# Will this change to a Trainium2 kernel pass its check?

The kernel runs 3 model parts in a row (sdxl, openelm, qwen317) on the 8 cores of one Trainium2 chip. It is written with Tile and Bass and kept as a source tree under src/, which a build step joins into one file. The check builds it, runs it in the instruction-level simulator with the race detector on, and compares the outputs with a reference. The source before the change passes.

## The change

~~~diff
--- a/src/common/consts.py
+++ b/src/common/consts.py
@@ -1,23 +1,27 @@
 from src.common.arena import F32, BF16
 from src.common.kernel import Alu
-VECTORS = {}
-ROWS = 0
-for _name, _n in (("sdxl_g_a", 10), ("sdxl_b_a", 10), ("sdxl_g_c", 10), ("sdxl_b_c", 10), ("sdxl_g_m", 10), ("sdxl_b_m", 10),
-                  ("sdxl_b_gate", 5), ("sdxl_b_up", 5), ("openelm_g_a", 12), ("openelm_g_m", 12), ("qwen317_g_m", 16)):
-    VECTORS[_name] = (ROWS, _n)
-    ROWS += _n
+GROUPS = ((("sdxl_g_a", 10), ("sdxl_b_a", 10)),
+          (("sdxl_g_c", 10), ("sdxl_b_c", 10), ("sdxl_g_m", 10), ("sdxl_b_m", 10), ("sdxl_b_gate", 5), ("sdxl_b_up", 5),
+           ("openelm_g_a", 12), ("openelm_g_m", 12), ("qwen317_g_m", 16)))
+VECTORS, ROWS = {}, [0, 0]
+for _g, _names in enumerate(GROUPS):
+    for _name, _n in _names:
+        VECTORS[_name] = (_g, ROWS[_g], _n)
+        ROWS[_g] += _n
 REGIONS = [
     ("ident", 130048, [128, 128], BF16, "setup", "end"),
     ("pair2", 130560, [128, 128], F32, "setup", "end"),
     ("pair4", 131072, [128, 128], F32, "setup", "end"),
-    ("vecs", 131584, [128, 128], F32, "s_self", "end"),
-    ("vstage", 132096, [128, 128], BF16, "setup", "s_self"),
+    ("vecs0", 131584, [128, 20], F32, "s_self", "s_self"),
+    ("vecs1", 131680, [128, 90], F32, "s_rows", "end"),
+    ("vstage0", 132096, [128, 128], BF16, "setup", "s_self"),
+    ("vstage1", 206720, [128, 128], BF16, "setup", "s_rows"),
     ("epsc", 211904, [128, 2], F32, "setup", "end"),
     ("identf", 211968, [128, 128], F32, "setup", "end"),
 ]
 def make(k):
     t, pool = k.t, k.pool
-    identf, pair2, pair4 = t["identf"], t["pair2"], t["pair4"]
+    identf = t["identf"]
     k.eps = {}
     for i, e in enumerate((1e-5, 1e-6)):
         k.eps[e] = t["epsc"][:, i:i + 1]
@@ -38,23 +42,25 @@
     pool.tensor_copy(t["permE"][:, :].rearrange("p (q m t) -> p q m t", q=4, m=2), identf[:, :].rearrange("p (m q t) -> p q m t", m=2, q=4))
     pool.memset(t["permQ"][:, :], 0.0)
     pool.tensor_copy(t["permQ"][:, :].rearrange("p (q m t) -> p q m t", q=4, m=2)[:, :, 0], identf[:, 0:64].rearrange("p (q t) -> p q t", q=4))
-def small_loads(k):
-    out = []
-    for name, (row, n) in VECTORS.items():
+def small_loads(k, group):
+    out, stage = [], k.t[f"vstage{group}"]
+    for name, (g, row, n) in VECTORS.items():
+        if g != group:
+            continue
         src = k.ins[name].rearrange("(k p) -> k p", p=128)
         if name.startswith("openelm"):
             src = k.ins[name].rearrange("(q j p) -> j q p", p=128, j=3)
-        out.append((k.t["vstage"], k.t["vstage"][row:row + n, :], src))
+        out.append((stage, stage[row:row + n, :], src))
     return out
-def turn_vectors(s):
-    t, n = s.k.t, ROWS
-    ps = s.k.pair[3][:, 1, :].bitcast(BF16)
-    m = s.pe.did(s.pe.eng.transpose(ps[:, 0:n], t["vstage"][0:n, :], t["ident"][0:n, 0:n]))
+def turn_vectors(s, group, bank):
+    t, n = s.k.t, ROWS[group]
+    ps = bank.bitcast(BF16)
+    m = s.pe.did(s.pe.eng.transpose(ps[:, 0:n], t[f"vstage{group}"][0:n, :], t["ident"][0:n, 0:n]))
     def copy():
         s.dve.wait(s.pe, m)
-        return s.dve.did(s.dve.eng.tensor_copy(t["vecs"][:, 0:n], ps[:, 0:n]))
+        return s.dve.did(s.dve.eng.tensor_copy(t[f"vecs{group}"][:, 0:n], ps[:, 0:n]))
     return copy
 def vec(k, name, i=0, n=1):
-    row, _ = VECTORS[name]
-    return k.t["vecs"][:, row + i:row + i + n]
+    group, row, _ = VECTORS[name]
+    return k.t[f"vecs{group}"][:, row + i:row + i + n]
 
--- a/src/common/setup.py
+++ b/src/common/setup.py
@@ -1,21 +1,23 @@
 import concourse.bass as bass
 from src.common import consts
-def small_loads(k):
+def own_rows(k):
     t, ins, pid = k.t, k.ins, k.pid
-    out = consts.small_loads(k)
-    own = lambda ap, pattern, **n: ap.rearrange(pattern, **n)[bass.ds(pid, 1)]
+    out = []
     for c in range(2):
         for h in range(2):
             p0 = 64 * c + 32 * h
             out.append((t["xr"], t["xr"][p0:p0 + 32, :], ins["sdxl_x"][bass.ds(pid * 32 + 256 * h, 32), 640 * c:640 * c + 640]))
-        for i, n in enumerate(("sdxl_b_o", "sdxl_b_co", "sdxl_b_down")):
+    for i, n in enumerate(("sdxl_b_o", "sdxl_b_co", "sdxl_b_down")):
+        for c in range(2):
             out.append((t["bias3"], t["bias3"][64 * c:64 * c + 64, i, :], ins[n][640 * c:640 * c + 640].unsqueeze(0).broadcast_to([64, 640])))
     return out
+def burst(k, name, eng, loads):
+    sem = k.tc.alloc_semaphore(name)
+    tensors = {id(t): t for t, _, _ in loads}
+    with k.tc.tile_critical(name=name, done={(sem, 16 * len(loads)): [t[:] for t in tensors.values()]}):
+        for _, part, source in loads:
+            eng.dma_start(out=part, in_=source).then_inc(sem, 16)
 def load(k, more):
-    loads = small_loads(k) + more
-    sem = k.tc.alloc_semaphore("small")
-    tensors = {id(t): t for t, _, _ in loads}
-    with k.tc.tile_critical(name="small", done={(sem, 16 * len(loads)): [t[:] for t in tensors.values()]}):
-        for _, part, source in loads:
-            k.act.dma_start(out=part, in_=source).then_inc(sem, 16)
+    burst(k, "small_act", k.act, consts.small_loads(k, 0))
+    burst(k, "small_pool", k.pool, own_rows(k) + consts.small_loads(k, 1) + more)
 
--- a/src/common/stream.py
+++ b/src/common/stream.py
@@ -5,11 +5,11 @@
     def __init__(self, k, loads):
         self.k, self.loads, self.i = k, loads, 0
         self.sems = [k.tc.alloc_semaphore(f"stream{i}") for i in range(RING)]
-    def go(self, *steps, hold=None):
+    def go(self, *steps, hold=()):
         k, done, counts = self.k, {}, [0] * RING
         with k.tc.tile_critical(name="stream_" + steps[0], done=done):
-            if hold is not None:
-                k.sp.keepalive_nop([k.sp.lower_ap(k.t[hold][:])])
+            for name in hold:
+                k.sp.keepalive_nop([k.sp.lower_ap(k.t[name][:])])
             for step in steps:
                 for tensor, part, source in self.loads[step]:
                     r = self.i % RING
@@ -19,6 +19,5 @@
                     counts[r] += 16
                     done.setdefault((self.sems[r], counts[r]), []).append(tensor[:])
                     self.i += 1
-            if hold is not None:
-                done[self.sems[r], counts[r]].append(k.t[hold][:])
+            done[self.sems[r], counts[r]].extend(k.t[name][:] for name in hold)
 
--- a/src/main.py
+++ b/src/main.py
@@ -5,7 +5,6 @@
 from src.openelm import attn as e_attn, ffn as e_ffn, hand_over, loads as e_loads, plan as e_plan, qkv as e_qkv, tables
 from src.qwen317 import ffn as q_ffn, intake as q_intake, loads as q_loads, plan as q_plan
 from src.sdxl import attn, cross_kv, ffn, intake, ln1, loads as s_loads, plan as s_plan, rows
-from src.common.exchange import all_gather
 STEPS = ["setup", "s_self", "s_ckv", "s_mix", "s_rows", "s_ag", "s_ffn", "s_rs", "e_in", "e_kv", "e_attn", "e_ag", "e_ffn", "e_rs",
          "q_in", "q_ag", "q_ffn", "q_rs", "q_sum", "end"]
 ALL8, FOUR = ("core_a", "core_b", "hbm"), ("core_a", "core_b")
@@ -26,29 +25,33 @@
     setup.load(k, tables.small_loads(k))
     consts.make(k)
     k.pool.memset(t["mixS"][:], 0.0)
+    intake.run(k)
+    consts.make_more(k)
+    tables.make(k)
     with section(k, "self") as s:
         attn.run(s, ln1.run(s))
     attn.exchange(k)
-    intake.run(k)
-    consts.make_more(k)
-    tables.make(k)
     cross_kv.run(k)
     cross_kv.exchange(k)
-    stream.go("wcq", "wco", "up", hold="mixR")
+    stream.go("wcq", "wco", "gate", hold=["mixR", "ckR", "cvR"])
     rows.run(k)
-    all_gather(k, [(t["h3R"][:], t["h3S"][:].rearrange("p k n -> p (k n)"))])
-    stream.go("down", "e_qkv", "e_wo", hold="h3R")
+    ffn.gather(k)
+    stream.go("up", "down", "e_qkv", "e_wo", hold=["h3R"])
     ffn.run(k)
     ffn.exchange(k)
     hand_over.run(k)
     e_qkv.exchange(k)
     hand_over.copy_out(k)
-    stream.go("e_up", "e_down", hold="kvR")
+    stream.go("e_up", "e_down", hold=["kvR", "y0R"])
     e_attn.run(k)
+    e_ffn.gather(k)
+    stream.go("q_up", "q_down", hold=["e_hR"])
     e_ffn.run(k)
-    stream.go("q_up", "q_down", hold="e_rsR")
+    e_ffn.exchange(k)
     q_intake.run(k)
+    q_ffn.gather(k)
     q_ffn.run(k)
+    q_ffn.exchange(k)
     q_intake.copy_out(k)
     q_ffn.finish(k)
 
--- a/src/openelm/attn.py
+++ b/src/openelm/attn.py
@@ -60,5 +60,5 @@
         s.ready(s.dve, d, t["e_hS"])
         s.finished(s.pe, *(t[x] for x in ("e_qT", "kvR", "ident", "identf", "pair4", "e_mask", "e_v", "e_P", "e_PT", "e_mT", "e_wo", "resid", "e_xn", "ste")), *k.pair)
         s.finished(s.act, *(t[x] for x in ("e_P", "e_PT", "e_mT", "e_xn", "ste", "epsc")), *k.pair)
-        s.finished(s.dve, *(t[x] for x in ("e_v", "e_P", "e_xn", "ste", "vecs", "resid")), *k.pair)
+        s.finished(s.dve, *(t[x] for x in ("e_v", "e_P", "e_xn", "ste", "vecs1", "resid")), *k.pair)
 
--- a/src/openelm/ffn.py
+++ b/src/openelm/ffn.py
@@ -41,7 +41,6 @@
         s.ready(dve, dve.n, src)
 def run(k):
     t = k.t
-    all_gather(k, [(t["e_hR"][:], t["e_hS"][:].rearrange("p k n -> p (k n)"))])
     with section(k, "openelm_ffn") as s:
         s.act.eng.preload_act_table(Act.Silu)
         banks = Banks(s)
@@ -49,6 +48,11 @@
         s.finished(s.pe, t["e_hR"], t["e_wg"], t["e_wu"], t["e_wdn"], t["e_hid"])
         s.finished(s.act, t["e_sil"], *k.pair)
         s.finished(s.dve, t["e_sil"], t["e_hid"], *k.pair)
+def gather(k):
+    t = k.t
+    all_gather(k, [(t["e_hR"][:], t["e_hS"][:].rearrange("p k n -> p (k n)"))])
+def exchange(k):
+    t = k.t
     scatter_sums(k, t["e_rsR"], [t["e_rsS0"], t["e_rsS1"]], 4)
 def finish(s):
     t, pe, dve = s.k.t, s.pe, s.dve
--- a/src/openelm/hand_over.py
+++ b/src/openelm/hand_over.py
@@ -15,7 +15,7 @@
         qkv.turn(s, qkv.rotate(s, n))
         s.finished(s.pe, *(t[x] for x in ("rsR", "identf", "ident", "permS", "pair4", "resid", "y0", "e_hT", "e_wqkv", "e_rot", "e_xn", "ste")), *k.pair)
         s.finished(s.act, *(t[x] for x in ("e_xn", "ste", "epsc", "e_q5")), *k.pair)
-        s.finished(s.dve, *(t[x] for x in ("e_xn", "ste", "vecs", "e_hT", "resid", "e_q5", "e_rot", "e_sq", "e_tmp", "e_tab", "e_qT")), *k.pair)
+        s.finished(s.dve, *(t[x] for x in ("e_xn", "ste", "vecs1", "e_hT", "resid", "e_q5", "e_rot", "e_sq", "e_tmp", "e_tab", "e_qT")), *k.pair)
         s.finished(s.pool, *(t[x] for x in ("e_q5", "e_tmp", "e_tab")))
 def copy_out(k):
     t = k.t
--- a/src/qwen317/ffn.py
+++ b/src/qwen317/ffn.py
@@ -51,15 +51,19 @@
         lane, out = (dve, act)[n % 2], t[f"q_rsS{n}"]
         lane.wait(pe, c)
         s.ready(lane, lane.did(lane.eng.tensor_copy(out[:], ps) if lane is dve else lane.eng.copy(out[:], ps)), out)
+def gather(k):
+    t = k.t
+    all_gather(k, [(t["q_hR"][:], t["q_hS"][:].rearrange("p a n -> p (a n)"))])
 def run(k):
     t = k.t
-    all_gather(k, [(t["q_hR"][:], t["q_hS"][:].rearrange("p a n -> p (a n)"))])
     with section(k, "qwen_ffn") as s:
         s.act.eng.preload_act_table(Act.Silu)
         down(s, up(s, gains(s)))
         s.finished(s.pe, t["q_hT"], t["q_wg"], t["q_wu"], t["q_hn"], t["q_hid"], t["q_wdn"], t["ident"])
-        s.finished(s.act, t["q_hR"], t["q_hT"], t["vecs"], t["q_sil"], *k.pair)
-        s.finished(s.dve, t["q_hR"], t["q_hT"], t["vecs"], t["q_sil"], t["q_hn"], t["q_hid"], *k.pair)
+        s.finished(s.act, t["q_hR"], t["q_hT"], t["vecs1"], t["q_sil"], *k.pair)
+        s.finished(s.dve, t["q_hR"], t["q_hT"], t["vecs1"], t["q_sil"], t["q_hn"], t["q_hid"], *k.pair)
+def exchange(k):
+    t = k.t
     rows = lambda n: t["q_rsR"][16 * n:16 * n + 16]
     send(k, [(rows(n), t[f"q_rsS{n}"][:], "rearrange", "R (S t) f -> S t R f", {}) for n in range(4)], [t["q_rsR"][:]])
 def finish(k):
--- a/src/sdxl/attn.py
+++ b/src/sdxl/attn.py
@@ -93,8 +93,8 @@
     heads.turn(9)
     heads.mix(4)
     s.finished(s.pe, *(t[n] for n in ("s_wq", "s_wk", "s_wv", "hT", "qT", "kT", "v", "PT", "ident")), k.pair[1], k.pair[2], k.pair[3])
-    s.finished(s.act, *(t[n] for n in ("qT", "v", "P", "PT", "mixS", "hT", "junk", "st1", "st2", "vecs", "epsc", "x1", "x3")), *k.pair)
-    s.finished(s.dve, *(t[n] for n in ("kT", "v", "P", "PT", "hT", "st1", "st2", "vecs", "x0", "x1", "x2", "x3", "xn0", "xn1", "xn2", "xn3")), *k.pair)
+    s.finished(s.act, *(t[n] for n in ("qT", "v", "P", "PT", "mixS", "hT", "junk", "st1", "st2", "vecs0", "epsc", "x1", "x3")), *k.pair)
+    s.finished(s.dve, *(t[n] for n in ("kT", "v", "P", "PT", "hT", "st1", "st2", "vecs0", "x0", "x1", "x2", "x3", "xn0", "xn1", "xn2", "xn3")), *k.pair)
 def exchange(k):
     t = k.t
     send(k, [(t["mixR"][:].rearrange("p s (r u) -> p s r u", r=8), t["mixS"][:], "rearrange", "R p S s u -> S p s R u", {})], [t["mixR"][:]])
--- a/src/sdxl/cross_kv.py
+++ b/src/sdxl/cross_kv.py
@@ -28,9 +28,10 @@
 def exchange(k):
     t = k.t
     all_gather(k, [(t["ckR"][:], t["ckvS"][:, 0:160]), (t["cvR"][:], t["ckvS"][:, 160:320])])
-def turn_keys(s, pair):
+def turn_keys(s, pair, free):
     t, pe, dve = s.k.t, s.pe, s.dve
     ck = t["ckR"][:].rearrange("p r f -> p (r f)")
+    pe.wait(dve, free)
     for part, n in ((0, 8), (1, 2)):
         ps = pair[:, part, :].bitcast(BF16).rearrange("p (k n) -> p k n", k=8)
         for i in range(n):
--- a/src/sdxl/ffn.py
+++ b/src/sdxl/ffn.py
@@ -1,29 +1,35 @@
 from src.common.banks import Banks
 from src.common.consts import vec
-from src.common.exchange import scatter_sums
+from src.common.exchange import all_gather, scatter_sums
 from src.common.kernel import Act, Alu
 from src.common.order import section
 def up(s, banks):
     t, pe, act, dve = s.k.t, s.pe, s.act, s.dve
     h3 = t["h3R"][:].rearrange("p r (k m t) -> p k m r t", k=10, m=4)
-    done = []
-    for i in range(5):
-        counts, taken = [], [banks.take(), banks.take()]
-        for (_, ps), w in zip(taken, (t["s_wg"], t["s_wu"])):
-            for kk in range(10):
-                inst = pe.eng.matmul(ps, w[:, kk, 128 * i:128 * i + 128], h3[:, kk], start=kk == 0, stop=kk == 9)
-            counts.append(pe.did(inst))
-        (gq, gp), (uq, up_) = taken
-        gel = t["gel"][:, i % 2, :]
-        act.wait(pe, counts[0])
+    gates, ups, done = {}, {}, []
+    def product(out, w, i):
+        q, ps = banks.take()
+        for kk in range(10):
+            inst = pe.eng.matmul(ps, w[:, kk, 128 * i:128 * i + 128], h3[:, kk], start=kk == 0, stop=kk == 9)
+        out[i] = q, ps, pe.did(inst)
+    def hidden(i):
+        (gq, gp, g), (uq, up_, u), gel = gates[i], ups[i], t["gel"][:, i % 2, :]
+        act.wait(pe, g)
         if i > 1:
             act.wait(dve, done[i - 2])
         a = act.did(act.eng.activation(gel, gp, Act.Gelu_apprx_tanh, bias=vec(s.k, "sdxl_b_gate", i)))
         banks.read(gq, act, a)
-        dve.wait(pe, counts[1])
+        dve.wait(pe, u)
         dve.wait(act, a)
         done.append(dve.did(dve.eng.scalar_tensor_tensor(out=t["hid"][:, i, :], in0=up_, scalar=vec(s.k, "sdxl_b_up", i), in1=gel, op0=Alu.add, op1=Alu.mult)))
         banks.read(uq, dve, done[i])
+    for i in range(3):
+        product(gates, t["s_wg"], i)
+    for i in range(5):
+        product(ups, t["s_wu"], i)
+        hidden(i)
+        if i + 3 < 5:
+            product(gates, t["s_wg"], i + 3)
     return done
 def down(s, banks, hid):
     t, pe, act, dve = s.k.t, s.pe, s.act, s.dve
@@ -50,8 +56,11 @@
         hid = up(s, banks)
         down(s, banks, hid)
         s.finished(s.pe, t["h3R"], t["s_wg"], t["s_wu"], t["s_wdn"], t["hid"])
-        s.finished(s.act, t["gel"], t["vecs"], *k.pair)
-        s.finished(s.dve, t["gel"], t["hid"], t["vecs"], *k.pair)
+        s.finished(s.act, t["gel"], t["vecs1"], *k.pair)
+        s.finished(s.dve, t["gel"], t["hid"], t["vecs1"], *k.pair)
+def gather(k):
+    t = k.t
+    all_gather(k, [(t["h3R"][:], t["h3S"][:].rearrange("p k n -> p (k n)"))])
 def exchange(k):
     scatter_sums(k, k.t["rsR"], [k.t[f"rsS{m}"] for m in range(4)], 2)
 def finish(s):
--- a/src/sdxl/ln1.py
+++ b/src/sdxl/ln1.py
@@ -51,7 +51,7 @@
 def run(s):
     n, normed = {}, {}
     s.act.eng.preload_act_table_set("natural_log_exp_and_others")
-    copy = turn_vectors(s)
+    copy = turn_vectors(s, 0, s.k.pair[3][:, 1, :])
     n[0] = stats_dve(s, 0)
     n[1] = stats_act(s, 1)
     n[2] = stats_dve(s, 2)
@@ -63,6 +63,6 @@
     normed[2] = normalize(s, 2, n[2])
     normed[3] = normalize(s, 3, n[3])
     second = turn(s, 1, normed)
-    s.finished(s.pe, *(s.k.t[f"xn{j}"] for j in range(4)), s.k.t["ident"], s.k.t["vstage"])
+    s.finished(s.pe, *(s.k.t[f"xn{j}"] for j in range(4)), s.k.t["ident"], s.k.t["vstage0"])
     return first, second
 
--- a/src/sdxl/loads.py
+++ b/src/sdxl/loads.py
@@ -16,7 +16,9 @@
     for n in ("cq", "co"):
         w = tiles(ins["sdxl_w_" + n])
         out["w" + n] = [(t["s_w" + n], t["s_w" + n][:, 5 * i:5 * i + 5, :], w[:, 5 * i:5 * i + 5, :]) for i in range(2)]
-    out["up"] = [(t["s_wg"], t["s_wg"][:], tiles(ins["sdxl_w_gate"])), (t["s_wu"], t["s_wu"][:], tiles(ins["sdxl_w_up"]))]
+    for n in ("gate", "up"):
+        dst, w = t["s_w" + n[0]], tiles(ins["sdxl_w_" + n])
+        out[n] = [(dst, dst[:, 5 * i:5 * i + 5, :], w[:, 5 * i:5 * i + 5, :]) for i in range(2)]
     out["down"] = [(t["s_wdn"], t["s_wdn"][:], tiles(ins["sdxl_w_down"]))]
     return out
 
--- a/src/sdxl/plan.py
+++ b/src/sdxl/plan.py
@@ -35,7 +35,7 @@
     ("xr", 204800, [128, 640], BF16, "setup", "s_ckv"),
     ("mem", 111360, [128, 2048], BF16, "setup", "s_ckv"),
     ("memT", 115456, [128, 16, 128], BF16, "s_ckv", "s_ckv"),
-    ("ckvS", 206080, [128, 320], BF16, "s_ckv", "s_ckv"),
+    ("ckvS", 146432, [128, 320], BF16, "s_ckv", "s_ckv"),
     ("ckT", 147456, [128, 10, 128], BF16, "s_rows", "s_rows"),
     ("c_xn", 150016, [128, 640], BF16, "s_rows", "s_rows"),
     ("h2T", 151296, [128, 10, 64], BF16, "s_rows", "s_rows"),
--- a/src/sdxl/rows.py
+++ b/src/sdxl/rows.py
@@ -1,3 +1,4 @@
+from src.common.consts import turn_vectors
 from src.common.fold import halves, layer_norm, project, turn
 from src.common.kernel import Alu
 from src.common.order import section
@@ -11,10 +12,13 @@
         parts = lambda i: 64 if i % 3 == 2 else 128
         n = project(s, k.pair[0], lambda i: t["mixR"][0:parts(i), i % 3, 64 * (i // 3):64 * (i // 3) + 64],
                     lambda i: t["s_wo"][0:parts(i), i, :], range(12), resid=t["resid"])
+        copy = turn_vectors(s, 1, k.pair[3][:, 1, :])
         n = layer_norm(s, k.pair[0], n, t["c_xn"], t["stl"], k.pair[1][:, 0, :])
+        copied = copy()
         kept = keep(s, k.pair[0], 1)
+        s.dve.wait(s.dve, copied)
         n = turn(s, t["c_xn"], n, t["h2T"], k.pair[1][:, 1, :], "sdxl_g_c", "sdxl_b_c")
-        keys = cross_kv.turn_keys(s, k.pair[3])
+        keys = cross_kv.turn_keys(s, k.pair[3], copied)
         q = cross.queries(s, n, keys)
         cross.attend(s, q, keys)
         s.pe.wait(s.dve, kept)
@@ -24,7 +28,7 @@
         n = turn(s, t["f_xn"], n, t["h3S"], k.pair[1][:, 1, :], "sdxl_g_m", "sdxl_b_m")
         s.ready(s.dve, n, t["h3S"])
         s.finished(s.pe, *(t[x] for x in ("mixR", "s_wo", "resid", "identf", "ident", "pair2", "h2T", "s_wcq", "s_wco", "ckR", "cq", "cqT", "ckT",
-                                          "cvR", "cP", "cPT", "cmT", "c_xn", "f_xn", "stl")), *k.pair)
+                                          "cvR", "cP", "cPT", "cmT", "c_xn", "f_xn", "stl", "vstage1")), *k.pair)
         s.finished(s.act, *(t[x] for x in ("cq", "stl", "epsc", "stc", "cP", "cPT", "cmT")))
-        s.finished(s.dve, *(t[x] for x in ("resid", "bias3", "vecs", "h2T", "cq", "cqT", "ckT", "stc", "stl", "cP", "cPT", "cmT", "c_xn", "f_xn")), *k.pair)
+        s.finished(s.dve, *(t[x] for x in ("resid", "bias3", "vecs1", "h2T", "cq", "cqT", "ckT", "stc", "stl", "cP", "cPT", "cmT", "c_xn", "f_xn")), *k.pair)
 
~~~

## Review

The change moves tiles, splits the small loads over two queues and reorders sections. Where does src/sdxl/plan.py place each tile and until which step?

~~~text
$ cat -n src/sdxl/plan.py | sed -n '1,54p'
1	from src.common.arena import F32, BF16
2	REGIONS = [
3	    ("s_wq", 0, [128, 10, 320], BF16, "setup", "s_self"),
4	    ("s_wk", 6400, [128, 10, 320], BF16, "setup", "s_self"),
5	    ("s_wv", 12800, [128, 10, 320], BF16, "setup", "s_self"),
6	    ("s_wckv", 19200, [128, 2, 16, 160], BF16, "setup", "s_ckv"),
7	    ("s_wo", 29440, [128, 12, 1280], BF16, "setup", "s_rows"),
8	    ("s_wcq", 60160, [128, 10, 1280], BF16, "setup", "s_rows"),
9	    ("s_wco", 85760, [128, 10, 1280], BF16, "setup", "s_rows"),
10	    ("s_wg", 0, [128, 10, 640], BF16, "s_mix", "s_ffn"),
11	    ("s_wu", 12800, [128, 10, 640], BF16, "s_mix", "s_ffn"),
12	    ("s_wdn", 111360, [128, 5, 1280], BF16, "s_ag", "s_ffn"),
13	    ("permS", 130304, [128, 128], BF16, "setup", "e_in"),
14	    ("stl", 132352, [128, 20], F32, "s_rows", "s_rows"),
15	    ("resid", 133376, [128, 640], F32, "setup", "end"),
16	    ("bias3", 135936, [128, 3, 640], BF16, "setup", "s_rows"),
17	    ("mixR", 139776, [128, 3, 256], BF16, "s_ckv", "s_rows"),
18	    ("ckR", 141312, [128, 8, 160], BF16, "s_ckv", "s_rows"),
19	    ("cvR", 143872, [128, 8, 160], BF16, "s_ckv", "s_rows"),
20	    ("h3R", 146432, [128, 8, 640], BF16, "s_ag", "s_ffn"),
21	    ("rsR", 156672, [128, 8, 640], BF16, "s_rs", "e_in"),
22	    ("y0R", 166912, [128, 8, 640], BF16, "e_kv", "q_in"),
23	    *((f"x{j}", 156672 + 2560 * j, [128, 1280], BF16, "setup", "s_self") for j in range(4)),
24	    *((f"xn{j}", 166912 + 2560 * j, [128, 1280], BF16, "s_self", "s_self") for j in range(4)),
25	    ("junk", 146432, [128, 1280], BF16, "s_self", "s_self"),
26	    ("st1", 132608, [128, 64], F32, "s_self", "s_self"),
27	    ("st2", 132864, [128, 30], F32, "s_self", "s_self"),
28	    ("hT", 177152, [128, 10, 512], BF16, "s_self", "s_self"),
29	    ("qT", 187392, [128, 3, 256], BF16, "s_self", "s_self"),
30	    ("kT", 188928, [128, 3, 512], BF16, "s_self", "s_self"),
31	    ("v", 192000, [128, 4, 320], BF16, "s_self", "s_self"),
32	    ("P", 194560, [128, 4, 512], BF16, "s_self", "s_self"),
33	    ("PT", 198656, [128, 2, 4, 256], BF16, "s_self", "s_self"),
34	    ("mixS", 202752, [128, 8, 3, 32], BF16, "setup", "s_ckv"),
35	    ("xr", 204800, [128, 640], BF16, "setup", "s_ckv"),
36	    ("mem", 111360, [128, 2048], BF16, "setup", "s_ckv"),
37	    ("memT", 115456, [128, 16, 128], BF16, "s_ckv", "s_ckv"),
38	    ("ckvS", 206080, [128, 320], BF16, "s_ckv", "s_ckv"),
39	    ("ckT", 147456, [128, 10, 128], BF16, "s_rows", "s_rows"),
40	    ("c_xn", 150016, [128, 640], BF16, "s_rows", "s_rows"),
41	    ("h2T", 151296, [128, 10, 64], BF16, "s_rows", "s_rows"),
42	    ("cq", 152576, [128, 640], BF16, "s_rows", "s_rows"),
43	    ("cqT", 153856, [128, 10, 64], BF16, "s_rows", "s_rows"),
44	    ("cmT", 155136, [128, 10, 64], BF16, "s_rows", "s_rows"),
45	    ("cP", 194560, [128, 10, 128], BF16, "s_rows", "s_rows"),
46	    ("cPT", 197120, [128, 10, 128], BF16, "s_rows", "s_rows"),
47	    ("stc", 132864, [128, 32], F32, "s_rows", "s_rows"),
48	    ("f_xn", 177152, [128, 640], BF16, "s_rows", "s_rows"),
49	    ("h3S", 178432, [128, 10, 64], BF16, "s_rows", "s_ag"),
50	    ("hid", 187392, [128, 5, 512], BF16, "s_ffn", "s_ffn"),
51	    ("gel", 192512, [128, 2, 512], BF16, "s_ffn", "s_ffn"),
52	    *((f"rsS{m}", 194560 + 2560 * m, [128, 1280], BF16, "s_ffn", "s_rs") for m in range(4)),
53	    ("y0", 204800, [128, 640], BF16, "e_in", "e_kv"),
54	]
~~~

The change gives new addresses to ckvS, vecs1 and vstage1, so the placement rule decides whether an overlap is refused. What does src/common/arena.py check when it places a tile, and in what terms are the lifetimes compared?

~~~text
$ cat -n src/common/arena.py | sed -n '1,27p'
1	from concourse import mybir
2	F32, BF16 = mybir.dt.float32, mybir.dt.bfloat16
3	SLAB = 212480
4	SIZE = {F32: 4, BF16: 2}
5	class Arena:
6	    def __init__(self, nc, steps):
7	        self.nc, self.steps, self.regions, self.at = nc, steps, [], {}
8	        slab = nc.alloc_sbuf_tensor("arena", [128, SLAB // 4], F32)
9	        self.base = nc.lookup_mloc(slab).addr
10	        self.pair = [nc.alloc_psum_tensor(f"pair{i}", [128, 2, 512], F32) for i in range(4)]
11	    def place(self, name, offset, shape, dtype, first, last):
12	        size = SIZE[dtype]
13	        for n in shape[1:]:
14	            size *= n
15	        a, b = self.steps.index(first), self.steps.index(last)
16	        assert a <= b and name not in self.at, f"{name}: {first} comes after {last}, or a name used twice"
17	        assert offset % 32 == 0 and offset + size <= SLAB, f"{name}: [{offset}, {offset + size}) does not fit"
18	        for other, lo, hi, c, d in self.regions:
19	            clash = offset < hi and lo < offset + size and a <= d and c <= b
20	            assert not clash, f"{name} and {other} share bytes while both are live"
21	        self.regions.append((name, offset, offset + size, a, b))
22	        self.at[name] = self.nc.alloc_sbuf_tensor_at(name, list(shape), dtype, offset=self.base + offset)
23	    def place_all(self, table):
24	        for row in table:
25	            self.place(*row)
26	    def __getitem__(self, name):
27	        return self.at[name]
~~~

Arena line 19 rejects shared bytes when step ranges overlap; vecs1 is 131680 plus 90*4, ending at 132040, below vstage0 at 132096. ckvS at 146432 follows junk and precedes h3R. Which plan rows place tiles by offset from setup onwards in openelm?

~~~text
$ grep -rnE '^ +\*?\(*f?"[A-Za-z0-9_{}]+", ?[0-9]+' src/openelm/plan.py
3:    ("e_wqkv", 25600, [128, 12, 1152], BF16, "s_ag", "e_in"),
4:    ("e_wo", 53248, [128, 6, 1536], BF16, "s_ag", "e_attn"),
5:    ("e_wg", 71680, [128, 12, 448], BF16, "e_kv", "e_ffn"),
6:    ("e_wu", 82432, [128, 12, 448], BF16, "e_kv", "e_ffn"),
7:    ("e_wdn", 93184, [112, 4, 1536], BF16, "e_kv", "e_ffn"),
8:    ("e_tab", 207360, [96, 4, 5, 32], F32, "s_ckv", "e_in"),
9:    ("e_mask", 209920, [128, 256], BF16, "s_ckv", "e_attn"),
10:    ("permE", 210432, [128, 128], BF16, "setup", "q_in"),
11:    ("e_cs", 210688, [96, 2, 32], BF16, "setup", "s_ckv"),
12:    ("e_g", 210816, [96, 2, 64], BF16, "setup", "s_ckv"),
13:    ("e_iq", 211072, [128, 1], F32, "setup", "s_ckv"),
14:    ("e_ik", 201728, [128, 256], F32, "s_ckv", "s_ckv"),
15:    ("kvR", 139776, [128, 3, 256], BF16, "e_kv", "e_attn"),
16:    ("e_hR", 146432, [128, 8, 384], BF16, "e_ag", "e_ffn"),
17:    ("e_rsR", 156672, [128, 8, 384], BF16, "e_rs", "q_in"),
18:    ("y1R", 166912, [128, 8, 384], BF16, "q_ag", "q_sum"),
19:    ("ste", 132352, [128, 32], F32, "e_in", "q_in"),
20:    ("e_xn", 177152, [128, 384], BF16, "e_in", "e_attn"),
21:    ("e_hT", 178176, [128, 12, 32], BF16, "e_in", "e_in"),
22:    ("e_q5", 179200, [96, 5, 64], F32, "e_in", "e_in"),
23:    ("e_tmp", 180480, [96, 4, 5, 32], F32, "e_in", "e_in"),
24:    ("e_rot", 183040, [96, 6, 64], BF16, "e_in", "e_in"),
25:    ("e_kvS", 183808, [128, 96], BF16, "e_in", "e_kv"),
26:    ("e_qT", 184064, [64, 3, 128], BF16, "e_in", "e_attn"),
27:    ("e_v", 184832, [128, 3, 2, 64], BF16, "e_attn", "e_attn"),
28:    ("e_P", 185600, [128, 3, 256], BF16, "e_attn", "e_attn"),
29:    ("e_sq", 187392, [96, 5, 64], F32, "e_in", "e_in"),
30:    ("e_PT", 187392, [128, 3, 2, 128], BF16, "e_attn", "e_attn"),
31:    ("e_mT", 188928, [128, 6, 32], BF16, "e_attn", "e_attn"),
32:    ("e_hS", 189440, [128, 12, 32], BF16, "e_attn", "e_ag"),
33:    ("e_hid", 190208, [112, 4, 256], BF16, "e_ffn", "e_ffn"),
34:    ("e_sil", 192512, [112, 2, 256], BF16, "e_ffn", "e_ffn"),
35:    *((f"e_rsS{m}", 194560 + 3072 * m, [128, 1536], BF16, "e_ffn", "e_rs") for m in range(2)),
36:    ("y1", 200704, [128, 384], BF16, "q_in", "q_ag"),
~~~

The arena compares step indexes and not real order. Hazards opened: e_ik at 201728 precedes s_self tile PT at 198656; ckvS lies under h3R. The change puts the openelm scatter behind the q_up stream and leaves the gathers and scatters in their order with the compute sections. Which semaphore and tiles does src/common/exchange.py use for all_gather, scatter_sums and send?

~~~text
$ cat -n src/common/exchange.py | sed -n '1,15p'
1	ALL = [list(range(8))]
2	def send(k, sends, acquire, stream=None):
3	    with k.tc.collective(replica_groups=ALL, shared_outs=acquire, sems=1, stream=stream) as cc:
4	        (recv,) = cc.sems
5	        inc = 0
6	        for dst, src, kind, pattern, sizes in sends:
7	            inc += cc.remote_dma_broadcast_einops(dst, src, remote_sem=recv, sizes=sizes or None, **{kind: pattern})
8	        cc.wait_inc(recv, inc, acquire=acquire)
9	def all_gather(k, pairs, stream=None):
10	    send(k, [(dst, src, "repeat", "R p f -> S p R f", {}) for dst, src in pairs], [dst for dst, _ in pairs], stream)
11	def scatter_sums(k, dst, tiles, parts):
12	    rows = 16 * parts
13	    sends = [(dst[rows * m:rows * m + rows].rearrange_multi_partition("(c t) r f -> c t r f", c=parts), src[:], "rearrange",
14	              "R (S t) (c f) -> S c t R f", dict(c=parts)) for m, src in enumerate(tiles)]
15	    send(k, sends, [dst[:]])
~~~

Exchange sends remotely in a Tile collective with one semaphore and an acquire list. The section rows now turns the second group of vectors inside pair[3] between other uses of PSUM. rows.py calls project, layer_norm, halves and turn from src/common/fold.py. Which engine reads or writes each PSUM bank and tile there, and with which waits?

~~~text
$ cat -n src/common/fold.py | sed -n '1,51p'
1	from src.common.arena import BF16
2	from src.common.consts import vec
3	from src.common.kernel import Act, Alu
4	EPS_LN, EPS_RMS = 1e-5, 1e-6
5	def halves(ap):
6	    return ap.rearrange("p (a n) -> p a n", a=2)
7	def project(s, pair, lhs, w, steps, resid=None):
8	    pe, t = s.pe, s.k.t
9	    if resid is not None:
10	        for b in range(2):
11	            pe.eng.matmul(pair[:, b, 0:320], t["identf"][:, :], resid[:, 320 * b:320 * b + 320], start=True, stop=False)
12	    for i in steps:
13	        for b in range(2):
14	            for c in range(2):
15	                col = 640 * c + 320 * b
16	                inst = pe.eng.matmul(pair[64 * c:64 * c + 64, b, 0:320], lhs(i), w(i)[:, col:col + 320],
17	                                     start=resid is None and i == steps[0], stop=i == steps[-1])
18	    return pe.did(inst)
19	def layer_norm(s, pair, n, xn, st, small):
20	    k, pe, act, dve = s.k, s.pe, s.act, s.dve
21	    bn, mom, tot = st[:, 0:12].rearrange("p (a b) -> p a b", b=6), st[:, 12:14], st[:, 14:18]
22	    dve.wait(pe, n)
23	    for b in range(2):
24	        m = dve.did(dve.eng.bn_stats(out=bn[:, b, :], in_=pair[:, b, 0:320]))
25	    dve.wait(dve, m)
26	    dve.wait(dve, dve.did(dve.eng.bn_aggr(out=mom, in_=bn)))
27	    m = dve.did(dve.eng.scalar_tensor_tensor(out=mom[:, 1:2], in0=mom[:, 0:1], scalar=mom[:, 0:1], in1=mom[:, 1:2], op0=Alu.mult, op1=Alu.add))
28	    pe.wait(dve, m)
29	    m = pe.did(pe.eng.matmul(small[:, 0:2], k.t["pair2"][:, :], mom, start=True, stop=True))
30	    dve.wait(pe, m)
31	    dve.wait(dve, dve.did(dve.eng.tensor_copy(tot[:, 0:2], small[:, 0:2])))
32	    m = dve.did(dve.eng.scalar_tensor_tensor(out=tot[:, 2:3], in0=tot[:, 0:1], scalar=tot[:, 0:1], in1=tot[:, 1:2], op0=Alu.mult, op1=Alu.subtract))
33	    act.wait(dve, m)
34	    r = tot[:, 3:4]
35	    act.wait(act, act.did(act.eng.activation(r, tot[:, 2:3], Act.Ln, scale=-1.0, bias=k.eps[EPS_LN])))
36	    m = act.did(act.eng.activation(r, r, Act.Exp, scale=-0.5))
37	    dve.wait(act, m)
38	    return dve.did(dve.eng.tensor_scalar(out=halves(xn[:]), in0=pair[:, :, 0:320], scalar1=tot[:, 0:1], scalar2=r, op0=Alu.subtract, op1=Alu.mult))
39	def turn(s, xn, n, out, bank, gain, bias):
40	    k, pe, act, dve = s.k, s.pe, s.act, s.dve
41	    ps = bank.bitcast(BF16)[:, 0:640].rearrange("p (j n) -> p j n", j=5)
42	    pe.wait(dve, n)
43	    for j in range(5):
44	        inst = pe.eng.transpose(ps[:, j, :], xn[:, 128 * j:128 * j + 128], k.t["ident"][:, :])
45	    m = pe.did(inst)
46	    dve.wait(pe, m)
47	    for c in range(2):
48	        for j in range(5):
49	            m = dve.did(dve.eng.tensor_scalar(out=out[:, 5 * c + j, :], in0=ps[:, j, 64 * c:64 * c + 64], scalar1=vec(k, gain, 5 * c + j),
50	                                              scalar2=vec(k, bias, 5 * c + j), op0=Alu.mult, op1=Alu.add))
51	    return m
~~~

The SDXL feed-forward loop is reordered by the change to start three gates before the first up product, so the take and read bookkeeping matters. How does src/common/banks.py choose the next bank, and what happens on a take whose reader was never recorded?

~~~text
$ cat -n src/common/banks.py | sed -n '1,12p'
1	class Banks:
2	    def __init__(self, s, order=range(8)):
3	        self.s, self.order, self.i, self.free = s, list(order), 0, {}
4	    def take(self):
5	        q = self.order[self.i % len(self.order)]
6	        self.i += 1
7	        if q in self.free:
8	            self.s.pe.wait(*self.free[q])
9	        return q, self.s.k.pair[q // 2][:, q % 2, :]
10	    def read(self, q, lane, n):
11	        self.free[q] = (lane, n)
12	        return lane, n
~~~

Banks.take waits for the recorded reader, and turn_keys writes both banks of pair[3] after copied. The pool queue will now load rows by pid. Which docs lines restrict a dma_start from gpsimd?

~~~text
$ grep -rnE 'def partition_id|SWDGE|[Ss]oftware DGE|swdge|gpsimd.*(dma_start|DMA queue|DMA ring)|[Pp]ool.*(descriptor|dma_start)' docs
(library or docs, not printed)
~~~

The reuse of ckvS bytes by the remotely written h3R depends on how a collective acquires its shared outputs. Which docs lines speak of shared_outs or of a send's source?

~~~text
$ grep -rnE 'ready signal|read its source|read their source|source.*(send|broadcast)|(send|broadcast).*source|entry barrier|shared_outs' docs
(library or docs, not printed)
~~~

The first docs grep pointed to docs/trainium-docs/engines/05-dma-engines.md lines 169 to 197, a count rule for semaphores that a kernel itself attaches to pool DMAs; the second, to 02-tile.md line 87, which names shared_outs. Does the rule bear on the small_pool semaphore?

~~~text
$ cat -n docs/trainium-docs/engines/05-dma-engines.md | sed -n '167,204p'
(library or docs, not printed)
~~~

Lines 180 to 189 of 05-dma-engines.md make a clear of a pool load's kernel semaphore stray if it comes after the semaphore's first counted change and before its release. How do docs describe done= semaphores, their reset, and the pool drain of a critical?

~~~text
$ grep -rnE '`?done=|done=\{|no_gpsimd_drain|gpsimd drain|inc_swdge_sem|critical.*(clear|reset|lower)|(clear|reset|lower)s?.*critical' docs/trainium-docs/programming-models/02-tile.md
(library or docs, not printed)
~~~

The grep pointed to 02-tile.md lines 118 to 160 for done=, where values count from section entry and left-out hand-placed tensors keep drains. Which duties does Tile take on for a section with done=?

~~~text
$ cat -n docs/trainium-docs/programming-models/02-tile.md | sed -n '133,164p'
(library or docs, not printed)
~~~

Lines 151 to 164 of 02-tile.md list what Tile does for a section with done=; the list of the kernel's duties and a reset outside loops were not shown. Open: y0R's writer before the hold. Which src lines name y0R, pid, ckvS or e_ik?

~~~text
$ grep -rnE 'pid\b|y0R|ckvS|e_ik|dma_start' src
src/sdxl/cross_kv.py:24:        act.did(act.eng.copy(t["ckvS"][:, :], k.pair[2][:, 0, 0:320]))
src/sdxl/cross_kv.py:26:        s.finished(act, t["memT"], t["ckvS"], k.pair[3], k.pair[2])
src/sdxl/cross_kv.py:30:    all_gather(k, [(t["ckR"][:], t["ckvS"][:, 0:160]), (t["cvR"][:], t["ckvS"][:, 160:320])])
src/sdxl/plan.py:22:    ("y0R", 166912, [128, 8, 640], BF16, "e_kv", "q_in"),
src/sdxl/plan.py:38:    ("ckvS", 206080, [128, 320], BF16, "s_ckv", "s_ckv"),
src/sdxl/loads.py:5:    half, x = k.pid % 2, ins["sdxl_x"]
src/qwen317/intake.py:34:            k.act.dma_start(out=out[q, h], in_=t["y1R"][p0:p0 + 16])
src/qwen317/ffn.py:86:        (k.sp, k.act)[q % 2].dma_start(out=out[q], in_=t["y2R"][32 * q:32 * q + 16])
src/common/stream.py:18:                    k.sp.dma_start(out=part, in_=source).then_inc(self.sems[r], 16)
src/common/setup.py:4:    t, ins, pid = k.t, k.ins, k.pid
src/common/setup.py:6:    own = lambda ap, pattern, **n: ap.rearrange(pattern, **n)[bass.ds(pid, 1)]
src/common/setup.py:10:            out.append((t["xr"], t["xr"][p0:p0 + 32, :], ins["sdxl_x"][bass.ds(pid * 32 + 256 * h, 32), 640 * c:640 * c + 640]))
src/common/setup.py:20:            k.act.dma_start(out=part, in_=source).then_inc(sem, 16)
src/common/kernel.py:15:        self.pid = tc.nc.partition_id()
src/openelm/tables.py:11:                out.append((t["e_cs"], t["e_cs"][p0:p0 + 16, i, :], ins[n][bass.ds(k.pid * 16 + 128 * h, 16), :]))
src/openelm/tables.py:18:            out.append((t["e_iq"], t["e_iq"][p0:p0 + 16, :], pos[bass.ds(k.pid * 16 + 128 * h, 16), :]))
src/openelm/tables.py:22:    pool.iota(t["e_ik"][:], pattern=[[16, 8], [128, 2], [1, 16]], base=0, channel_multiplier=0, allow_small_or_imprecise_dtypes=True)
src/openelm/tables.py:23:    pool.tensor_scalar(out=t["e_mask"][:], in0=t["e_ik"][:], scalar1=t["e_iq"][:, 0:1], scalar2=-1e30, op0=Alu.is_gt, op1=Alu.mult)
src/openelm/hand_over.py:22:    all_gather(k, [(t["y0R"][:], t["y0"][:])], "outputs")
src/openelm/hand_over.py:27:            k.act.dma_start(out=out[c, h], in_=t["y0R"][p0:p0 + 32])
src/openelm/plan.py:14:    ("e_ik", 201728, [128, 256], F32, "s_ckv", "s_ckv"),
~~~

The grep showed y0R gathered at hand_over.py line 22, ahead of the e_up stream; the engines where pid is valid were not shown. Pool pid, the pool semaphore's reset and the send-source rule stay open. Does the changed kernel pass?

## Verdict

1. The change splits vectors and small loads, puts most of the small loads on pool, advances intake and tables, moves ckvS, widens holds and reorders gate and up products.
2. Vectors: fold.py line 49 reads them on DVE; the new DVE wait on copied precedes that turn. turn_keys makes PE wait for copied before overwriting pair[3]. vstage1 is in PE's finished list. Closed.
3. Bytes: vecs1 ends at 131680+90*4=132040, below vstage0 at 132096. vstage1 starts at 206720, after xr and y0 end at 204800+1280=206080, and ends at 206976, below e_tab at 207360. Closed by arena.py line 19 and the sdxl and openelm plans.
4. e_ik (201728), written on pool at tables.py line 22, is now used before PT (198656 to 202752). By 02-tile.md line 154, tensors that alloc_sbuf_tensor_at placed on shared bytes under different names are aliases, and Tile orders accesses to them outside a done= body and at its edges. Closed.
5. Banks: banks.py lines 7 and 8 wait for the recorded reader. Up 3 and up 4 retake banks 0 and 1 after hidden 0 and 1. Closed.
6. Holds: y0R is gathered at hand_over.py line 22 before its stream; e_hR is gathered before its stream. No deadlock cycle was found.
7. ckvS (146432) now lies under h3R. Whether peers' writes into h3R come after the send's read of ckvS was not shown. Open, likely covered.
8. Weightiest: a semaphore that the kernel itself attaches to pool DMAs may take no stray change until it is released (05-dma-engines.md lines 171 to 181). small_pool has one incrementing queue; Tile's final reset and pool's pid were not read. Open, likely harmless. The kernel likely passes.

Forecast: passes.

## The check

~~~text
tile_stack_sdxl_openelm_qwen317.py: 33 modules, 1366 lines
Relative error of output 0 in the simulator: 5.079e-03
Relative error of output 1 in the simulator: 6.381e-03
Relative error of output 2 in the simulator: 7.505e-03
1 passed
~~~

## What the pass rests on

The check printed 1 passed with relative errors up to 7.505e-03, so the changed kernel passes. The candidate is the PE wait on copied in turn_keys of src/sdxl/cross_kv.py. Under which message name does the race detector in the simulator report?

~~~text
$ grep -rnE 'RaceCondition|race_detector|class .*Race|vector clock|happens.before' lib/concourse/bass_interp.py
(library or docs, not printed)
~~~

In src/sdxl/cross_kv.py, which PE instructions lie between the wait on free and the overwriting of bank 1 of pair[3]?

~~~text
$ cat -n src/sdxl/cross_kv.py | sed -n '28,42p'
28	def exchange(k):
29	    t = k.t
30	    all_gather(k, [(t["ckR"][:], t["ckvS"][:, 0:160]), (t["cvR"][:], t["ckvS"][:, 160:320])])
31	def turn_keys(s, pair, free):
32	    t, pe, dve = s.k.t, s.pe, s.dve
33	    ck = t["ckR"][:].rearrange("p r f -> p (r f)")
34	    pe.wait(dve, free)
35	    for part, n in ((0, 8), (1, 2)):
36	        ps = pair[:, part, :].bitcast(BF16).rearrange("p (k n) -> p k n", k=8)
37	        for i in range(n):
38	            b = 8 * part + i
39	            inst = pe.eng.transpose(ps[:, i, :], ck[:, 128 * b:128 * b + 128], t["ident"][:, :])
40	        dve.wait(pe, pe.did(inst))
41	        m = dve.did(dve.eng.tensor_copy(t["ckT"][:, 8 * part:8 * part + n, :], ps[:, 0:n, :]))
42	    return dve, m
~~~

Line 34 of src/sdxl/cross_kv.py is followed by eight transposes into bank 0 and two into bank 1 of pair[3]; bass_interp.py imports RaceCondition from a separate detector, whose clock rule those lines did not show. Does the check fail when line 34 alone is removed?

turn_vectors lets PE write the second vector group into pair[3][:,1,:], and DVE copies it to vecs1. turn_keys then writes two key transposes into that bank. Line 34 of cross_kv.py makes PE wait for the copied count first. Without it, turn's earlier PE wait covers just the layer_norm result, one DVE count before copied, so PE may overwrite the bank while DVE still reads it. The detector should report an unordered DVE read and PE write.

~~~diff
--- a/src/sdxl/cross_kv.py
+++ b/src/sdxl/cross_kv.py
@@ -31,7 +31,6 @@
 def turn_keys(s, pair, free):
     t, pe, dve = s.k.t, s.pe, s.dve
     ck = t["ckR"][:].rearrange("p r f -> p (r f)")
-    pe.wait(dve, free)
     for part, n in ((0, 8), (1, 2)):
         ps = pair[:, part, :].bitcast(BF16).rearrange("p (k n) -> p k n", k=8)
         for i in range(n):
~~~

A data race is likely: RaceCondition on pair3 between the DVE copy into vecs1 and the PE transposes of turn_keys at lines 38 to 39, likely on several workers; no deadlock or build refusal should come.

~~~text
tile_stack_sdxl_openelm_qwen317.py: 33 modules, 1365 lines
E   concourse.bass_interp.WorkerRaceCondition: Worker process crashed during simulation: 1 (exit code 1), 3 (exit code 1), 4 (exit code 1), 5 (exit code 1), 6 (exit code 1), 7 (exit code 1), 8 (exit code 1)
E   Worker 1 raised bass_rust.PsumBankConflict: PSUM bank conflict (core 0): PE WRITE(pair3) and the earlier DVE READ(pair3) both use PSUM bank 7, partitions 0-31, and nothing orders them: the earlier instruction is DVE instruction #73 and engine PE is only synchronized with DVE instructions through #72. Two engines may not access one 2048-byte PSUM bank within the same 32-partition quadrant at the same time, reads included and whether or not their bytes overlap (here partitions 0-127 on DVE and 0-127 on PE): the bank is one single-ported RAM per partition and the hardware does not arbitrate. On trn2 the NEFF runs to completion and NRT reports TRAINIUM_NC_ERROR_TYPE_PSUM_COLLISION (NRT_EXEC_COMPLETED_WITH_ERR, code 1004), a colliding read can return corrupted data and a colliding Activation or DVE write is mostly dropped; measured for every pairing of a PE write, an Activation read or write and a DVE read or write in one block, clean across quadrants and across banks. Order the two with a semaphore wait, or put them on different banks. (neuron-cc's scheduler fences such pairs, in a p
E   Prior Instruction I-935 : DVE TensorCopy wait:S[lane_act]>=45 out=[dt.float32@timed_kernel/vecs1_105_set:[[90, 128], [1, 90]]] in=[dt.bfloat16@pair3_set+1024:[[2048, 128], [1, 90]]]  update:S[lane_dve]++1 layer=timed_kernel
E   Current Instruction I-965 :  PE Matmult out=[dt.bfloat16@pair3_set+1024:[[2048, 128], [1, 128]]] in=[dt.bfloat16@timed_kernel/ident_101_set:[[128, 128], [1, 128]], dt.bfloat16@timed_kernel/ckR_125_set+1024:[[1280, 128], [1, 128]]] start_tensor_calc=True stop_tensor_calc=True is_transpose=True tile_size=(128, 128) tile_position=(0, 0)  layer=timed_kernel
E   Prior READ AP: PhysicalAccessPattern(ap=[[2048, 128], [1, 90]], offset=1024, dtype=dt.bfloat16, dynamic_ap_info=None, memref='pair3', memsetref='pair3_set', shape_register=None, bass_ap=None)
E   Current WRITE AP: PhysicalAccessPattern(ap=[[2048, 128], [1, 128]], offset=1024, dtype=dt.bfloat16, dynamic_ap_info=None, memref='pair3', memsetref='pair3_set', shape_register=None, bass_ap=None)
E   Prior Instruction Traceback:
E     File "test_sim_stack_sdxl_openelm_qwen317.py", line 1161, in test_tile_stack_sdxl_openelm_qwen317
E       _rtest()
E     File "test_sim_stack_sdxl_openelm_qwen317.py", line 867, in test_tile_stack_sdxl_openelm_qwen317
E       _ret = tile_stack_sdxl_openelm_qwen317_kernel(tc, ins, outs)
E     File "src/main.py:37, in tile_stack_sdxl_openelm_qwen317_kernel
E       sdxl_rows__run(k)
E     File "src/sdxl/rows.py:17, in sdxl_rows__run
E       copied = copy()
E     File "src/common/consts.py:61, in copy
E       return s.dve.did(s.dve.eng.tensor_copy(t[f"vecs{group}"][:, 0:n], ps[:, 0:n]))
E   Current Instruction Traceback:
E     File "test_sim_stack_sdxl_openelm_qwen317.py", line 1161, in test_tile_stack_sdxl_openelm_qwen317
E       _rtest()
E     File "test_sim_stack_sdxl_openelm_qwen317.py", line 867, in test_tile_stack_sdxl_openelm_qwen317
E       _ret = tile_stack_sdxl_openelm_qwen317_kernel(tc, ins, outs)
E     File "src/main.py:37, in tile_stack_sdxl_openelm_qwen317_kernel
E       sdxl_rows__run(k)
E     File "src/sdxl/rows.py:21, in sdxl_rows__run
E       keys = sdxl_cross_kv__turn_keys(s, k.pair[3], copied)
E     File "src/sdxl/cross_kv.py:38, in sdxl_cross_kv__turn_keys
E       inst = pe.eng.transpose(ps[:, i, :], ck[:, 128 * b:128 * b + 128], t["ident"][:, :])
E   (The other workers' errors are in this exception's `raised`, and on stderr.)
1 failed
~~~

## Why

In the rows section, turn_vectors in src/common/consts.py has PE transpose vstage1 into pair[3][:, 1, :], and DVE copies the result to vecs1. turn_keys in src/sdxl/cross_kv.py later has PE write two key transposes into the same bank. Its PE wait on free, the copy's count, orders the two; with it the check passed. With that wait alone removed, the check stopped with PsumBankConflict, reported through WorkerRaceCondition: the copy was DVE instruction #73, and PE was synchronized with DVE only through #72. The runs do not isolate the other parts of the change, such as the pool loads, ckvS under h3R, or the holds.

In these runs, PE's rewrite of the bank held with a wait on the DVE copy's count and failed when synchronized one DVE instruction short; before the change, rows had no such copy ahead of turn_keys.

Read before the verdict: src/sdxl/plan.py:1-54, src/common/arena.py:1-27, src/common/exchange.py:1-15, src/common/fold.py:1-51, src/common/banks.py:1-12, docs/trainium-docs/engines/05-dma-engines.md:167-204, docs/trainium-docs/programming-models/02-tile.md:133-164.
